# Will this change to a Trainium2 kernel pass its check?

The kernel runs 3 model parts in a row (switch, bloom560, glmedge) on the 8 cores of one Trainium2 chip. It is written with Tile and Bass and kept as a source tree under src/, which a build step joins into one file. The check builds it, runs it in the instruction-level simulator with the race detector on, and compares the outputs with a reference. The source before the change passes.

## The change

~~~diff
--- a/src/bloom560/attention.py
+++ b/src/bloom560/attention.py
@@ -2,6 +2,9 @@
 from src.common.kernel import ACTF, ALU
 PHASES = ((0, 0), (1, 0), (0, 1), (1, 1))
 SLOTS = 4
+V = (slice(0, 128), slice(2, 130))
+OWN = (slice(0, 64), slice(63, 127))
+SUM = (64, 127)
 class Phase:
     def __init__(self, k, x, t):
         self.k, self.x, self.t = k, x, t
@@ -69,16 +72,16 @@
             k.act.wait(nc.tensor, t["sent", self.x - 2])
         k.act.wait(nc.tensor, t["exp", s])
         for i in range(first, 4 * c + 4):
-            out = a.bank(6 + self.x % 2)[:, 65 * (i - 4 * c) : 65 * (i - 4 * c) + 65]
+            out = a.bank(6 + self.x % 2)[:, 128 * (i - 4 * c) : 128 * (i - 4 * c) + 128]
             p = a.pt2[:, s % SLOTS, 128 * (i - first) : 128 * (i - first) + 128]
-            last = nc.tensor.matmul(out, p, a.v2[:, j, self.h, :], start=j == 0 and i == first, stop=i == j, skip_group_check=True)
+            last = nc.tensor.matmul(out, p, a.v2[:, j, V[self.h]], start=j == 0 and i == first, stop=i == j, skip_group_check=True)
         t["mix", s] = t["mixed", self.x] = k.pe(last)
     def finish(self):
         k, a, nc, v, dve, bank = self.k, self.k.a, self.k.nc, self.k.nc.vector, self.k.dve, 6 + self.x % 2
-        out = a.bank(bank)[:, 0:260].rearrange("p (u e) -> p u e", u=4)
+        out = a.bank(bank).rearrange("p (u e) -> p u e", u=4)
         k.pe.wait(v, self.t["mixed", self.x])
-        dve.wait(v, dve(v.reciprocal(a.rec2[:, 0:4], out[:, :, 64])))
-        dve.wait(nc.tensor, dve(v.tensor_tensor(a.nat2[:], out[:, :, 0:64], a.rec2[:, 0:4].unsqueeze(2).broadcast_to([128, 4, 64]), op=ALU.mult)))
+        dve.wait(v, dve(v.reciprocal(a.rec2[:, 0:4], out[:, :, SUM[self.h]])))
+        dve.wait(nc.tensor, dve(v.tensor_tensor(a.nat2[:], out[:, :, OWN[self.h]], a.rec2[:, 0:4].unsqueeze(2).broadcast_to([128, 4, 64]), op=ALU.mult)))
         turned = a.bank(bank, dtype=BF)[0:64, 0:512]
         for u in range(4):
             last = nc.tensor.transpose(turned[:, 128 * u : 128 * u + 128], a.nat2[:, u, :], a.ident[:])
--- a/src/bloom560/plan.py
+++ b/src/bloom560/plan.py
@@ -9,7 +9,7 @@
     **stack(
         A0,
         ("y0b", [768], BF), ("z2", [768], BF), ("z2t", [2, 6, 64], BF), ("qa2", [1024], BF), ("ka2", [1024], BF), ("qb2", [1024], BF), ("kb2", [1024], BF),
-        ("vt2", [1024], BF), ("v2", [8, 2, 65], BF), ("pt2", [4, 512], BF), ("nat2", [4, 64], BF), end=A0 + 22_016,
+        ("vt2", [1024], BF), ("v2", [8, 130], BF), ("pt2", [4, 512], BF), ("nat2", [4, 64], BF), end=A0 + 22_016,
     ),
     **stack(A0 + 22_016, ("zall2_0", [8, 6, 64], BF), ("zall2_1", [8, 6, 64], BF), ("mix2", [8, 128], BF), ("got2", [8, 128], BF)),
     **stack(A0 + 22_016, ("hid2", [32, 128], BF), ("h3t", [8, 128], BF), ("z3", [1024], BF)),
--- a/src/bloom560/prepare.py
+++ b/src/bloom560/prepare.py
@@ -14,7 +14,7 @@
     k.dve.wait(v, tick)
     v.memset(a.ka2[64:66, :], 1.0)
     v.memset(a.kb2[0:2, :], 1.0)
-    k.dve(v.memset(a.v2[:, :, :, 64:65], 1.0))
+    k.dve(v.memset(a.v2[:, :, 64::65], 1.0))
 def alongside(k):
     a, g, v, s, pool, dve, act = k.a, k.nc.gpsimd, k.nc.vector, k.nc.scalar, k.pool, k.dve, k.act
     ints = a.alibi2[:, 1, :].bitcast(a.counti.dtype)
--- a/src/bloom560/qkv.py
+++ b/src/bloom560/qkv.py
@@ -24,6 +24,6 @@
     for i in range(4):
         last = nc.tensor.transpose(vt[:, 128 * i : 128 * i + 128], a.vt2[:, 512 * c + 128 * i : 512 * c + 128 * i + 128], a.ident[:])
     pe.wait(s, pe(last))
-    t["v"] = k.act, k.act(s.copy(a.v2[:, 4 * c : 4 * c + 4, :, 0:64], vt.rearrange("p (i h e) -> p i h e", i=4, h=2)))
+    t["v"] = k.act, k.act(s.copy(a.v2[:, 4 * c : 4 * c + 4, :].rearrange("p i (h e) -> p i h e", h=2)[:, :, :, 0:64], vt.rearrange("p (i h e) -> p i h e", i=4, h=2)))
     return t
 
--- a/src/bloom560/sections.py
+++ b/src/bloom560/sections.py
@@ -1,6 +1,6 @@
 from src.bloom560 import attention, front, load, mlp, outproj, prepare, qkv
 from src.common.norm import LN_EXP
-from src.common.order import section
+from src.common.order import finished, section
 from src.common.warm import warm
 from src.glmedge import front as glm_front
 from src.glmedge import load as glm_load
@@ -11,13 +11,15 @@
         k, "bloom_norm",
         pe="ps comb back_in ident z2 vrows wraw2 ba2 wext2 bx2 zeros",
         act="ps y0b mv2 z2t",
-        dve="ps y0b st2 mv2 z2 z2t cols bias2 qa2 qb2 ka2 kb2 v2",
+        dve="ps y0b st2 mv2 z2 cols bias2 qa2 qb2 ka2 kb2 v2",
     ):
         prepare.biases(k)
         warm(k, 6, 6)
         front.norm(k, *combine.combine(k))
+        finished(k, k.dve, "z2t")
         prepare.pad(k)
 def attend(k):
+    nc = k.nc
     with section(
         k, "bloom_attention",
         pe="ps ident wqkv2 zall2_0 zall2_1 vt2 qa2 qb2 ka2 kb2 cc2 future pt2 v2 nat2 zeros",
@@ -26,11 +28,16 @@
         pool="strip3 odd3",
     ):
         glm_front.constants(k)
-        load.load_up(k, (2, 7))
-        load.load_row_biases(k)
-        load.load_down(k, range(2, 7))
-        warm(k, 3, 30)
-        attention.attention(k, lambda c: qkv.project(k, c))
+        def project(c):
+            ticks = qkv.project(k, c)
+            if c:
+                k.pe.wait(nc.sync, k.pe.n)
+                load.load_up(k, (2, 7))
+                load.load_row_biases(k)
+                load.load_down(k, range(2, 5))
+            return ticks
+        warm(k, 3, 20)
+        attention.attention(k, project)
 def feed(k):
     nc = k.nc
     with section(
@@ -39,7 +46,7 @@
         act="ps mv2 shift2 z3 h3t gm2f bm2f hid2 cols y1b r3",
         dve="ps st2 mv2 shift2 z3 h3t gm2f bm2f y1b junk3 r3 odd3 odd3r odd3h x4own strip3 own3 g3 g3f w3g w3u",
     ):
-        late = load.load_down(k, (7,))
+        late = load.load_down(k, (5, 6, 7))
         gain = glm_load.load_gain(k)
         warm(k, 2, 12)
         ticks = outproj.project(k)
--- a/src/common/exchange.py
+++ b/src/common/exchange.py
@@ -22,16 +22,18 @@
             masks = [get_cc_xor_peer_info(arm.logical ^ r, r, node_id_4=arm.node_id_4).peer_dma_mask for r in range(1, 8)]
             cc.wait_inc(cc.sems[0], sum(mask.bit_count() for mask in masks), acquire=[every])
             store()
-def rows_to_rank0(k, tile, out):
+def rows_to_rank0(k, tile, every, out):
     sync, n = k.nc.sync, tile.shape[1]
-    every = k.nc.dram_tensor(f"{tile.display_name}_all", [8, 128, n], BF)
-    rows = out[:, :].rearrange("(b r j) f -> r b j f", b=4, r=8)
+    through_hbm = every is None
+    every = every if every is not None else k.nc.dram_tensor(f"{tile.display_name}_all", [8, 128, n], BF)
+    rows = out[:, :].rearrange("(b r j) f -> b j r f", b=4, r=8)
     def store():
         for b in range(4):
-            sync.dma_start(out=rows[0, b, :, :], in_=tile[32 * b : 32 * b + 32, :])
-        for r in range(1, 8):
-            sync.dma_start(out=rows[r, :, :, :], in_=every[r, :, :].rearrange("(b j) f -> b j f", b=4))
-    to_rank0(k, tile, every[:, :, :], lambda rank: every[rank, :, :], store)
+            sync.dma_start(out=rows[b, :, 0, :], in_=tile[32 * b : 32 * b + 32, :])
+            part = every[1:, 32 * b : 32 * b + 32, :].rearrange("r j f -> j r f") if through_hbm else every[32 * b : 32 * b + 32, 1:, :]
+            sync.dma_start(out=rows[b, :, 1:, :], in_=part)
+    place = (lambda rank: every[rank, :, :]) if through_hbm else (lambda rank: every[:, rank, :])
+    to_rank0(k, tile, every[:, :, :], place, store)
 def columns_to_rank0(k, tile, every, out):
     n = tile.shape[1]
     def store():
--- a/src/common/order.py
+++ b/src/common/order.py
@@ -13,19 +13,21 @@
             self.seen[engine] = tick
     def reset(self):
         self.n, self.seen = 0, {}
+def finished(k, counter, *names):
+    k.early.setdefault((counter.sem, counter.n), []).extend(getattr(k.a, x)[:] for x in names)
 @contextmanager
 def section(k, name, **uses):
     counters = dict(pe=k.pe, act=k.act, dve=k.dve, pool=k.pool)
     for c in counters.values():
         c.reset()
     k.stream.reset()
-    done = {}
+    k.early, done = {}, {}
     with k.tc.tile_critical(name=name, done=done):
         yield
         for which, names in uses.items():
             c = counters[which]
             assert c.n, (name, which)
             done.setdefault((c.sem, c.n), []).extend(getattr(k.a, x)[:] for x in names.split())
-        for key, tensors in k.stream.done.items():
+        for key, tensors in (*k.early.items(), *k.stream.done.items()):
             done.setdefault(key, []).extend(tensors)
 
--- a/src/glmedge/plan.py
+++ b/src/glmedge/plan.py
@@ -3,7 +3,7 @@
     **stack(WO2, ("w3g", [2, 8, 768], BF), ("w3u", [2, 8, 768], BF), end=A0 + 22_016),
     **stack(WU2, ("wd3", [6, 2048], BF)),
     **stack(A0 + 22_016, ("part3", [8, 256], BF), ("parts3", [8, 256], BF)),
-    **stack(WU2 + 24_576, ("y2all", [8, 256], BF)),
+    **stack(WU2 + 24_576, ("y2all", [8, 256], BF), ("y1all", [8, 1024], BF)),
     **stack(A0 + 30_208, ("hid3", [6, 128], BF), ("gate3", [768], F32), ("y2b", [256], BF), ("junk3", [512], BF), ("x4own", [8, 16], BF), end=A0 + 38_400),
     **stack(A0 + 45_088, ("x4", [8, 8, 16], BF)),
     **stack(
--- a/src/schedule.py
+++ b/src/schedule.py
@@ -14,12 +14,12 @@
         exchange(k, [(a.back_in[:], a.back[:])], rearrange=ROWS, sizes=dict(j=16))
         bloom.begin(k)
         exchange(k, [(out[:], a.z2t[:, c, :, :]) for c, out in enumerate((a.zall2_0, a.zall2_1))], repeat="R p k t -> S p R k t")
-        rows_to_rank0(k, a.y0b, k.outs[0])
         bloom.attend(k)
         exchange(k, [(a.got2[:], a.mix2[:])], rearrange=HEADS)
+        rows_to_rank0(k, a.y0b, None, k.outs[0])
         bloom.feed(k)
         exchange(k, [(a.x4[:], a.x4own[:])], repeat="R p k m -> S p R k m")
-        rows_to_rank0(k, a.y1b, k.outs[1])
+        rows_to_rank0(k, a.y1b, a.y1all, k.outs[1])
         glm.feed(k)
         exchange(k, [(a.parts3[:], a.part3[:])], rearrange="R p S f -> S p R f")
         glm.finish(k)
--- a/src/switch/experts.py
+++ b/src/switch/experts.py
@@ -22,9 +22,9 @@
     for c, tick in ready:
         c.wait(nc.tensor, tick)
     for m in range(FT):
-        out, cols = a.bank(5 + m % 2), slice(128 * m, 128 * m + 128)
-        if m >= 2:
-            dve.wait(nc.tensor, ticks[m - 2])
+        out, cols = a.bank((5, 6, 4, 7)[m % 4]), slice(128 * m, 128 * m + 128)
+        if m >= 4:
+            dve.wait(nc.tensor, ticks[m - 4])
         chain(nc, out[:, 0:SLOTS], ((a.w_e_gate[:, t, cols], a.hc[:, t, :]) for t in range(KT)))
         tick = pe(chain(nc, out[:, 256 : 256 + SLOTS], ((a.w_e_up[:, t, cols], a.hc[:, t, :]) for t in range(KT))))
         pe.wait(s, tick)
~~~

## Review

The diff alters attention PSUM layout, the v2 layout, DMA placement around attention, the y0b and y1b output paths, the early completion of z2t, and the bank rotation in the experts. How do the phases of src/bloom560/attention.py use the PSUM banks, and which waits guard each bank before the mix matmul writes it?

~~~text
$ cat -n src/bloom560/attention.py | sed -n '1,80p'
1	from src.common.arena import BF
2	from src.common.kernel import ACTF, ALU
3	PHASES = ((0, 0), (1, 0), (0, 1), (1, 1))
4	SLOTS = 4
5	class Phase:
6	    def __init__(self, k, x, t):
7	        self.k, self.x, self.t = k, x, t
8	        self.h, self.c = PHASES[x]
9	        self.q, self.key = (k.a.qb2, k.a.kb2) if self.h else (k.a.qa2, k.a.ka2)
10	        self.tiles, self.keys = range(4 * self.c, 4 * self.c + 4), range(4 * self.c + 4)
11	    def slot(self):
12	        s = self.t["s1"]
13	        self.t["s1"] += 1
14	        if ("read", s - 2) in self.t:
15	            counter, tick = self.t["read", s - 2]
16	            counter.wait(self.k.nc.tensor, tick)
17	        return s, self.k.a.bank(2 * (s % 2), 2)
18	    def score(self, i):
19	        k, a, nc = self.k, self.k.a, self.k.nc
20	        n, (s, out) = 128 * i + 128, self.slot()
21	        for x in range(0, n, 512):
22	            last = nc.tensor.matmul(out[:, x : min(n, x + 512)], self.q[:, 128 * i : 128 * i + 128], self.key[:, x : min(n, x + 512)], start=True, stop=True)
23	        k.pe.wait(nc.vector, k.pe(last))
24	        self.t["read", s] = k.dve, k.dve(nc.vector.tensor_tensor_reduce(
25	            out=out[:, 0:n], in0=out[:, 0:n], in1=a.alibi2[:, self.h, 1024 - n : 1024], scale=-1.0, scalar=3.0e38,
26	            op0=ALU.add, op1=ALU.min, accum_out=a.negm2[:, self.h, i : i + 1],
27	        ))
28	    def terms(self):
29	        a, v, h, dve = self.k.a, self.k.nc.vector, self.h, self.k.dve
30	        own = slice(self.tiles[0], self.tiles[-1] + 1)
31	        dve.wait(v, dve.n)
32	        dve.wait(v, dve(v.tensor_tensor(a.negm2[:, h, own], a.negm2[:, h, own], a.slr2[:, h, own], op=ALU.subtract)))
33	        dve.wait(v, dve(v.tensor_copy(a.cc2[:, h, own, 0], a.negm2[:, h, own])))
34	        self.t["terms", self.x] = dve(v.tensor_tensor(a.cc2[:, h, own, 1], a.negm2[:, h, own], a.cc2[:, h, own, 0], op=ALU.subtract))
35	    def rows(self):
36	        k, a, nc = self.k, self.k.a, self.k.nc
37	        k.dve.wait(nc.tensor, self.t["terms", self.x])
38	        s, out = self.slot()
39	        for i in self.tiles:
40	            last = nc.tensor.matmul(out[0:2, 128 * (i % 4) : 128 * (i % 4) + 128], a.cc2[:, self.h, i, :], a.ident[:], start=True, stop=True)
41	        k.pe.wait(nc.scalar, k.pe(last))
42	        at = 0 if self.h else 64
43	        tick = k.act(nc.scalar.copy(self.q[at : at + 2, 512 * self.c : 512 * self.c + 512], out[0:2, 0:512]))
44	        self.t["read", s] = k.act, tick
45	        self.t["rows", self.x] = tick
46	    def weigh(self, j):
47	        k, a, nc, t, c = self.k, self.k.a, self.k.nc, self.t, self.c
48	        s = t["s2"]
49	        t["s2"] += 1
50	        lo = max(128 * j, 512 * c)
51	        n = 512 * c + 512 - lo
52	        if j == 0:
53	            k.act.wait(nc.tensor, t["rows", self.x])
54	        if s >= 2:
55	            k.act.wait(nc.tensor, t["exp", s - 2])
56	        out, diagonal = a.bank(4 + s % 2)[:, 0:n], 128 * j >= 512 * c
57	        last = nc.tensor.matmul(out, self.key[:, 128 * j : 128 * j + 128], self.q[:, lo : lo + n], start=True, stop=not diagonal)
58	        if diagonal:
59	            last = nc.tensor.matmul(out[:, 0:128], a.ident[:], a.future[:], start=False, stop=True)
60	        k.pe.wait(nc.scalar, k.pe(last))
61	        if s >= SLOTS:
62	            k.pe.wait(nc.scalar, t["mix", s - SLOTS])
63	        t["exp", s] = k.act(nc.scalar.activation(a.pt2[:, s % SLOTS, 0:n], out, ACTF.Exp, bias=a.slr2[:, self.h, j : j + 1]))
64	        self.t[self.x, j] = s
65	    def mix(self, j):
66	        k, a, nc, t, c = self.k, self.k.a, self.k.nc, self.t, self.c
67	        s, first = t[self.x, j], max(j, 4 * c)
68	        if j == 0 and self.x >= 2:
69	            k.act.wait(nc.tensor, t["sent", self.x - 2])
70	        k.act.wait(nc.tensor, t["exp", s])
71	        for i in range(first, 4 * c + 4):
72	            out = a.bank(6 + self.x % 2)[:, 65 * (i - 4 * c) : 65 * (i - 4 * c) + 65]
73	            p = a.pt2[:, s % SLOTS, 128 * (i - first) : 128 * (i - first) + 128]
74	            last = nc.tensor.matmul(out, p, a.v2[:, j, self.h, :], start=j == 0 and i == first, stop=i == j, skip_group_check=True)
75	        t["mix", s] = t["mixed", self.x] = k.pe(last)
76	    def finish(self):
77	        k, a, nc, v, dve, bank = self.k, self.k.a, self.k.nc, self.k.nc.vector, self.k.dve, 6 + self.x % 2
78	        out = a.bank(bank)[:, 0:260].rearrange("p (u e) -> p u e", u=4)
79	        k.pe.wait(v, self.t["mixed", self.x])
80	        dve.wait(v, dve(v.reciprocal(a.rec2[:, 0:4], out[:, :, 64])))
~~~

Lines 65 to 75 show the mix in bank 6 + x % 2, with start set for j == 0 and i == first, the wait on sent of phase x - 2 and the wait on exp. Which loads, waits and section uses surround the attention in src/bloom560/sections.py before the change?

~~~text
$ cat -n src/bloom560/sections.py | sed -n '1,56p'
1	from src.bloom560 import attention, front, load, mlp, outproj, prepare, qkv
2	from src.common.norm import LN_EXP
3	from src.common.order import section
4	from src.common.warm import warm
5	from src.glmedge import front as glm_front
6	from src.glmedge import load as glm_load
7	from src.glmedge import mlp as glm_mlp
8	from src.switch import combine
9	def begin(k):
10	    with section(
11	        k, "bloom_norm",
12	        pe="ps comb back_in ident z2 vrows wraw2 ba2 wext2 bx2 zeros",
13	        act="ps y0b mv2 z2t",
14	        dve="ps y0b st2 mv2 z2 z2t cols bias2 qa2 qb2 ka2 kb2 v2",
15	    ):
16	        prepare.biases(k)
17	        warm(k, 6, 6)
18	        front.norm(k, *combine.combine(k))
19	        prepare.pad(k)
20	def attend(k):
21	    with section(
22	        k, "bloom_attention",
23	        pe="ps ident wqkv2 zall2_0 zall2_1 vt2 qa2 qb2 ka2 kb2 cc2 future pt2 v2 nat2 zeros",
24	        act="ps bias2 qa2 ka2 qb2 vt2 v2 slr2 pt2 mix2",
25	        dve="ps bias2 qb2 kb2 alibi2 negm2 slr2 cc2 rec2 nat2",
26	        pool="strip3 odd3",
27	    ):
28	        glm_front.constants(k)
29	        load.load_up(k, (2, 7))
30	        load.load_row_biases(k)
31	        load.load_down(k, range(2, 7))
32	        warm(k, 3, 30)
33	        attention.attention(k, lambda c: qkv.project(k, c))
34	def feed(k):
35	    nc = k.nc
36	    with section(
37	        k, "bloom_mlp",
38	        pe="ps zeros ones brow2 ident y0b got2 wo2 z3 h3t hid2 y1b odd3h " + " ".join(f"wu2_{i} wd2_{i}" for i in range(8)),
39	        act="ps mv2 shift2 z3 h3t gm2f bm2f hid2 cols y1b r3",
40	        dve="ps st2 mv2 shift2 z3 h3t gm2f bm2f y1b junk3 r3 odd3 odd3r odd3h x4own strip3 own3 g3 g3f w3g w3u",
41	    ):
42	        late = load.load_down(k, (7,))
43	        gain = glm_load.load_gain(k)
44	        warm(k, 2, 12)
45	        ticks = outproj.project(k)
46	        k.pe.wait(nc.sync, ticks[1])
47	        loaded = glm_load.load_gate_up(k) | {"g": gain}
48	        ready = outproj.norm(k, ticks)
49	        glm_front.own_rows(k)
50	        gelu = mlp.up(k, ready)
51	        k.pe.wait(nc.sync, k.pe.n)
52	        glm_load.load_down(k)
53	        nc.scalar.preload_act_table_set(LN_EXP)
54	        glm_mlp.fold(k, loaded)
55	        done = mlp.down(k, gelu, late)
56	        glm_front.turn(k, *glm_front.round_rows(k, done))
~~~

The sections file shows loads before the warm-up. Where does src/bloom560/plan.py place each tile, and which tiles share bytes?

~~~text
$ cat -n src/bloom560/plan.py | sed -n '1,23p'
1	from src.common.arena import A0, BF, F32, W0, WD2, WO2, WQ2, WU2, stack
2	PLAN = {
3	    **{f"wd2_{c}": (WD2 + 8192 * c, [4, 1024], BF) for c in range(8)},
4	    **{f"wu2_{c}": (WU2 + 8192 * c, [4096], BF) for c in range(8)},
5	    **stack(WO2, ("wo2", [8, 1024], BF)),
6	    **stack(WQ2, ("wraw2", [3, 6, 128], BF), ("wqkv2", [6, 3, 128], BF), end=A0),
7	    **stack(WU2 + 16_384, ("wext2", [3, 6, 128], BF), end=WU2 + 21_504),
8	    **stack(W0 + 57_344, ("alibi2", [2, 1024], F32), end=WU2),
9	    **stack(
10	        A0,
11	        ("y0b", [768], BF), ("z2", [768], BF), ("z2t", [2, 6, 64], BF), ("qa2", [1024], BF), ("ka2", [1024], BF), ("qb2", [1024], BF), ("kb2", [1024], BF),
12	        ("vt2", [1024], BF), ("v2", [8, 2, 65], BF), ("pt2", [4, 512], BF), ("nat2", [4, 64], BF), end=A0 + 22_016,
13	    ),
14	    **stack(A0 + 22_016, ("zall2_0", [8, 6, 64], BF), ("zall2_1", [8, 6, 64], BF), ("mix2", [8, 128], BF), ("got2", [8, 128], BF)),
15	    **stack(A0 + 22_016, ("hid2", [32, 128], BF), ("h3t", [8, 128], BF), ("z3", [1024], BF)),
16	    **stack(A0 + 38_944, ("y1b", [1024], BF), ("brow2", [2, 1024], BF), end=A0 + 45_088),
17	    **stack(
18	        A0 + 47_136,
19	        ("slope2", [2], BF), ("ga2", [6], BF), ("ba2", [6], BF), ("gx2", [6], BF), ("bx2", [6], BF), ("ga2f", [6], F32), ("gx2f", [6], F32),
20	        ("gm2", [8], BF), ("bm2", [8], BF), ("gm2f", [8], F32), ("bm2f", [8], F32), ("slr2", [2, 8], F32), ("negm2", [2, 8], F32),
21	        ("cc2", [2, 8, 2], BF), ("rec2", [8], F32), ("bias2", [4], F32), ("st2", [4, 6], F32), ("mv2", [2], F32), ("shift2", [1], F32), end=A0 + 48_160,
22	    ),
23	}
~~~

Where does src/glmedge/plan.py place wd3, y2all and the others, so that the new y1all can be located?

~~~text
$ cat -n src/glmedge/plan.py | sed -n '1,15p'
1	from src.common.arena import A0, BF, F32, WO2, WU2, stack
2	PLAN = {
3	    **stack(WO2, ("w3g", [2, 8, 768], BF), ("w3u", [2, 8, 768], BF), end=A0 + 22_016),
4	    **stack(WU2, ("wd3", [6, 2048], BF)),
5	    **stack(A0 + 22_016, ("part3", [8, 256], BF), ("parts3", [8, 256], BF)),
6	    **stack(WU2 + 24_576, ("y2all", [8, 256], BF)),
7	    **stack(A0 + 30_208, ("hid3", [6, 128], BF), ("gate3", [768], F32), ("y2b", [256], BF), ("junk3", [512], BF), ("x4own", [8, 16], BF), end=A0 + 38_400),
8	    **stack(A0 + 45_088, ("x4", [8, 8, 16], BF)),
9	    **stack(
10	        A0 + 38_400,
11	        ("own3", [128], BF), ("odd3", [16], BF), ("odd3r", [16], F32), ("odd3h", [2, 16], BF), ("r3", [2], F32), ("g3", [2, 8], BF), ("g3f", [2, 8], F32),
12	        end=A0 + 38_944,
13	    ),
14	    **stack(A0 + 48_160, ("strip3", [240], BF)),
15	}
~~~

The plans put y1all after y2all, so from WU2 + 28672 for 16384 bytes, across wu2_3 to wu2_5. How does src/common/exchange.py order the remote sends, the output stores and their waits before the change?

~~~text
$ cat -n src/common/exchange.py | sed -n '1,40p'
1	from concourse import mybir
2	from concourse.replica_groups import get_cc_xor_peer_info
3	from src.common.arena import BF
4	from src.common.kernel import CORES
5	def exchange(k, parts, **pattern):
6	    with k.tc.collective(replica_groups=CORES, shared_outs=[out for out, _ in parts], sems=len(parts) + 1) as cc:
7	        for (out, in_), sem in zip(parts, cc.sems):
8	            inc = cc.remote_dma_broadcast_einops(out, in_, remote_sem=sem, local_sem=cc.sems[-1], **pattern)
9	            cc.wait_inc(sem, inc, acquire=[out])
10	            cc.wait_inc(cc.sems[-1], k.nc.gpsimd.remote_dma_broadcast_local_sem_inc, acquire_for_writing=[in_], block_collective=True)
11	def to_rank0(k, tile, every, place, store):
12	    tc = k.tc
13	    with tc.collective(replica_groups=CORES, shared_outs=[every], sems=1, stream="outputs") as cc:
14	        for arm in tc.SwitchCoreId([mybir.EngineType.Pool, mybir.EngineType.SP], n=128):
15	            rank = arm.logical % 8
16	            if rank:
17	                peer = get_cc_xor_peer_info(arm.logical, rank, node_id_4=arm.node_id_4)
18	                route = dict(pid=peer.peer_pid, routing_id=peer.peer_routing_id, dma_engine_mask=peer.peer_dma_mask)
19	                cc.remote_dma(place(rank), tile[:], remote_sem=cc.sems[0], **route)
20	                continue
21	            cc.wait_entry_barrier(synchronizes=[])
22	            masks = [get_cc_xor_peer_info(arm.logical ^ r, r, node_id_4=arm.node_id_4).peer_dma_mask for r in range(1, 8)]
23	            cc.wait_inc(cc.sems[0], sum(mask.bit_count() for mask in masks), acquire=[every])
24	            store()
25	def rows_to_rank0(k, tile, out):
26	    sync, n = k.nc.sync, tile.shape[1]
27	    every = k.nc.dram_tensor(f"{tile.display_name}_all", [8, 128, n], BF)
28	    rows = out[:, :].rearrange("(b r j) f -> r b j f", b=4, r=8)
29	    def store():
30	        for b in range(4):
31	            sync.dma_start(out=rows[0, b, :, :], in_=tile[32 * b : 32 * b + 32, :])
32	        for r in range(1, 8):
33	            sync.dma_start(out=rows[r, :, :, :], in_=every[r, :, :].rearrange("(b j) f -> b j f", b=4))
34	    to_rank0(k, tile, every[:, :, :], lambda rank: every[rank, :, :], store)
35	def columns_to_rank0(k, tile, every, out):
36	    n = tile.shape[1]
37	    def store():
38	        k.nc.sync.dma_start(out=out[:, 0:n], in_=tile[:])
39	        k.nc.sync.dma_start(out=out[:, n:], in_=every[:, 1:, :].rearrange("p r f -> p (r f)"))
40	    to_rank0(k, tile, every[:], lambda rank: every[:, rank, :], store)
~~~

In the plans w3g and w3u end at A0 + 22016 over y0b. What are the offsets in src/common/arena.py, and how does it register overlapping tiles?

~~~text
$ cat -n src/common/arena.py | sed -n '1,35p'
1	from concourse import mybir
2	BF, F32, I32 = mybir.dt.bfloat16, mybir.dt.float32, mybir.dt.int32
3	SIZE = {BF: 2, F32: 4, I32: 4}
4	BYTES = 210_944
5	W0 = 0
6	WD2, WU2, WO2, WQ2 = 0, 65_536, 131_072, 147_456
7	A0 = 158_208
8	C0 = 206_848
9	def nbytes(free, dtype):
10	    n = SIZE[dtype]
11	    for x in free:
12	        n *= x
13	    return n
14	class Arena:
15	    def __init__(self, tc, *plans):
16	        nc = tc.nc
17	        nc.alloc_sbuf_tensor("arena", [128, BYTES], mybir.dt.uint8)
18	        base = nc.sbuf_base - BYTES
19	        self.plan = {}
20	        for plan in plans:
21	            for name, (offset, free, dtype) in plan.items():
22	                assert name not in self.plan and offset % 32 == 0 and offset + nbytes(free, dtype) <= BYTES, name
23	                self.plan[name] = (offset, free, dtype)
24	                setattr(self, name, nc.alloc_sbuf_tensor_at(name, [128, *free], dtype, offset=base + offset))
25	        self.ps = nc.alloc_psum_tensor("ps", [128, 4096], F32)
26	    def bank(self, b, n=1, dtype=F32):
27	        view = self.ps[:, 512 * b : 512 * (b + n)]
28	        return view if dtype == F32 else view.bitcast(dtype)
29	def stack(base, *items, end=BYTES):
30	    plan, at = {}, base
31	    for name, free, dtype in items:
32	        plan[name] = (at, free, dtype)
33	        at += -(-nbytes(free, dtype) // 32) * 32
34	    assert at <= end, (items[-1][0], at, end)
35	    return plan
~~~

From arena.py, 131072 + 2 * 24576 = 180224, so w3u spans 155648 to 180224 and covers y0b at 158208. Which banks does src/switch/experts.py use in its loops, and which waits guard banks 4 and 7?

~~~text
$ cat -n src/switch/experts.py | sed -n '1,69p'
1	from src.common.kernel import ACTF, ALU, chain
2	from src.switch.config import FT, KT, SLOTS
3	from src.switch.outproj import WIDE
4	def compaction(k):
5	    nc, a, pe = k.nc, k.a, k.pe
6	    ticks = []
7	    for bank, tiles in ((2, (0, 1)), (3, (2, 3)), (4, (4,)), (7, (5,))):
8	        outs = {t: a.bank(bank)[:, 256 * (t % 2) : 256 * (t % 2) + SLOTS] for t in tiles}
9	        for t in tiles:
10	            last = chain(nc, outs[t], ((a.sent_in[:, h, t::KT], a.compact[:, h, 0:SLOTS]) for h in range(2)))
11	        on_act = bank in (2, 4)
12	        eng, c = (nc.scalar, k.act) if on_act else (nc.vector, k.dve)
13	        pe.wait(eng, pe(last))
14	        for t in tiles:
15	            scale = a.gm1f[:, t : t + 1]
16	            ins = nc.scalar.activation(a.hc[:, t, :], outs[t], ACTF.Copy, scale=scale) if on_act else nc.vector.tensor_scalar_mul(a.hc[:, t, :], outs[t], scale)
17	            ticks.append((c, c(ins)))
18	    return ticks
19	def gate_up(k, ready, aside):
20	    nc, a, pe, dve, v, s = k.nc, k.a, k.pe, k.dve, k.nc.vector, k.nc.scalar
21	    ticks = []
22	    for c, tick in ready:
23	        c.wait(nc.tensor, tick)
24	    for m in range(FT):
25	        out, cols = a.bank(5 + m % 2), slice(128 * m, 128 * m + 128)
26	        if m >= 2:
27	            dve.wait(nc.tensor, ticks[m - 2])
28	        chain(nc, out[:, 0:SLOTS], ((a.w_e_gate[:, t, cols], a.hc[:, t, :]) for t in range(KT)))
29	        tick = pe(chain(nc, out[:, 256 : 256 + SLOTS], ((a.w_e_up[:, t, cols], a.hc[:, t, :]) for t in range(KT))))
30	        pe.wait(s, tick)
31	        if m >= 2:
32	            dve.wait(s, ticks[m - 2])
33	        k.act.wait(v, k.act(s.activation(a.relu1[:, m % 2, :], out[:, 0:SLOTS], ACTF.Relu)))
34	        ticks.append(dve(v.tensor_tensor(a.hid1[:, m, 0:SLOTS], a.relu1[:, m % 2, :], out[:, 256 : 256 + SLOTS], op=ALU.mult)))
35	        next(aside, None)
36	    return ticks
37	def down(k, hid, zeros):
38	    nc, a, pe = k.nc, k.a, k.pe
39	    k.pool.wait(nc.tensor, zeros)
40	    done = []
41	    for (lo, hi), low, high in zip(WIDE, (2, 3), (4, 7)):
42	        first, second = a.bank(low)[:, 0 : hi - lo], a.bank(high)[:, 0 : hi - lo]
43	        for m in range(FT):
44	            k.dve.wait(nc.tensor, hid[m])
45	            last = nc.tensor.matmul(first, a.hid1[:, m, 0:128], a.w_e_down[:, m, lo:hi], start=m == 0, stop=m == FT - 1)
46	        pe.wait(nc.scalar, pe(last))
47	        done.append((k.act, k.act(nc.scalar.copy(a.eo[:, 0, lo:hi], first))))
48	        for m in range(FT):
49	            part = second[64 * (m % 2) : 64 * (m % 2) + 64, :]
50	            last = nc.tensor.matmul(part, a.hid1[:, m, 128:192], a.w_e_down[:, m, lo:hi], start=m < 2, stop=m >= FT - 2)
51	        pe.wait(nc.vector, pe(last))
52	        done.append((k.dve, k.dve(nc.vector.tensor_copy(a.eo[:, 1, lo:hi], second))))
53	    return done
54	def expand(k, hid, done):
55	    nc, a, pe, dve = k.nc, k.a, k.pe, k.dve
56	    dve.wait(nc.tensor, hid[FT - 1])
57	    for (lo, hi), ready, banks in zip(WIDE, (done[:2], done[2:]), ((5, 6), (3, 3))):
58	        for c, tick in ready:
59	            c.wait(nc.tensor, tick)
60	        for h in range(2):
61	            out = a.bank(banks[h])[:, (hi - lo) * h * (lo > 0) : (hi - lo) * (h * (lo > 0) + 1)]
62	            last = chain(nc, out, ((a.expand[:, s, h, :], a.eo[:, s, lo:hi]) for s in range(2)))
63	            if lo == 0:
64	                eng, c, copy = (nc.vector, dve, nc.vector.tensor_copy) if h else (nc.scalar, k.act, nc.scalar.copy)
65	                pe.wait(eng, pe(last))
66	                c(copy(a.back[:, h, lo:hi], out))
67	        if lo:
68	            pe.wait(nc.scalar, pe(last))
69	            k.act(nc.scalar.copy(a.back[:, :, lo:hi], a.bank(3).rearrange("p (h f) -> p h f", h=2)))
~~~

experts.py waits for the ready ticks at lines 22 and 23. How does src/bloom560/mlp.py wait for the late down-projection chunks, and is the wait keyed on chunk numbers 5 and 6 as well as 7?

~~~text
$ cat -n src/bloom560/mlp.py | sed -n '1,35p'
1	from src.bloom560.config import FT, KT
2	from src.bloom560.outproj import HALVES, row_bias
3	from src.common.columns import turned
4	from src.common.kernel import ACTF
5	def up(k, ready):
6	    nc, a, pe, act, s = k.nc, k.a, k.pe, k.act, k.nc.scalar
7	    ticks = []
8	    for g in range(FT // 4):
9	        bank = a.bank(3 + g % 4)
10	        if g >= 4:
11	            act.wait(nc.tensor, ticks[g - 4])
12	        for m in range(4 * g, 4 * g + 4):
13	            for t in range(KT):
14	                if g == 0:
15	                    ready[t][0].wait(nc.tensor, ready[t][1])
16	                w = getattr(a, f"wu2_{t}")
17	                last = nc.tensor.matmul(bank[:, 128 * (m % 4) : 128 * (m % 4) + 128], w[:, 128 * m : 128 * m + 128], a.h3t[:, t, :], start=t == 0, stop=t == KT - 1)
18	        pe.wait(s, pe(last))
19	        for m in range(4 * g, 4 * g + 4):
20	            last = s.activation(a.hid2[:, m, :], bank[:, 128 * (m % 4) : 128 * (m % 4) + 128], ACTF.Gelu_apprx_tanh, bias=turned(a, "bloom560_b_up", m))
21	        ticks.append(act(last))
22	    return ticks
23	def down(k, ticks, late):
24	    nc, a = k.nc, k.a
25	    done = []
26	    for lo, hi in HALVES:
27	        row_bias(k, 1, lo)
28	        for m in range(FT):
29	            k.act.wait(nc.tensor, ticks[m // 4])
30	            if lo == 0 and m % 4 == 0 and m // 4 in late:
31	                nc.tensor.wait_ge(*late[m // 4])
32	            w = getattr(a, f"wd2_{m // 4}")
33	            last = nc.tensor.matmul(a.ps[:, lo:hi], a.hid2[:, m, :], w[:, m % 4, lo:hi], start=False, stop=m == FT - 1, skip_group_check=True)
34	        done.append(k.pe(last))
35	    return done
~~~

mlp.py waits on any chunk in late. Where does lib/concourse define collective, remote_dma, tile_critical and the entry barrier?

~~~text
$ grep -rnE 'def (collective|remote_dma\w*|tile_critical|wait_entry_barrier|wait_inc|SwitchCoreId|manual_schedule)|class \w*(Collective|Critical)\w*' lib/concourse
(library or docs, not printed)
~~~

What do the documents say about the done map and the start flag of a matmul?

~~~text
$ grep -rnE 'local_sem|acquire_for_writing|stream=|done=|zero region|pending.zero|entry barrier|remote_dma\(' docs
(library or docs, not printed)
~~~

The greps pointed to lines 118 to 160 of docs/trainium-docs/programming-models/02-tile.md for sections with done, to 02-psum.md for what a start clears, and to lib/concourse/tile.py lines 1108, 1200 and 2266. What do a section's entry, its done map and its resources promise in the Tile page?

~~~text
$ cat -n docs/trainium-docs/programming-models/02-tile.md | sed -n '114,175p'
(library or docs, not printed)
~~~

By the Tile page, in a section with done=, Tile orders an instruction of the body behind preceding work on the tensors that it accesses; at the body's edges, tensors that alloc_sbuf_tensor_at put on shared bytes under different names are ordered as if they overlapped. How does remote_dma at line 1108 of lib/concourse/tile.py record the source tile's read and its local completion?

~~~text
$ cat -n lib/concourse/tile.py | sed -n '1108,1142p'
(library or docs, not printed)
~~~

By tile.py lines 1108 to 1139, Tile assigns the completion that releases the source, unless the call names a local_sem. The ring size was not read. Does the check of the changed kernel agree with a pass?

## Verdict

1. Attention: 4 * 128 = 512 F32 columns fill one bank. Head 1 reads v2 columns 2 to 129, so its values sit at 63 to 126 and its sum at 127. A start clears the has_written bits, not the data, of the whole bank in the quadrants that the matmul writes (02-psum.md), and the sent wait of x - 2 stays. Closed.
2. Experts: compaction's ticks are awaited at experts.py lines 22 and 23; down reaches bank 4 after every hid[m]. The wait m - 4 matches four banks, and line 32 still guards relu1. Closed.
3. Loads: wd2_5 and wd2_6 move to feed, where mlp.py lines 30 and 31 wait for any chunk in late. The sync wait uses ticks PE reaches without these loads. Closed.
4. The weightiest: w3u, 155648 to 180224, covers y0b at 158208, now sent right before feed. The remote_dma call names no local_sem, so it gets a Tile completion semaphore; w3u and y0b are placed by alloc_sbuf_tensor_at under different names, and feed's section has done=, so Tile orders the body's load behind the earlier access to y0b. Closed by those rules.
5. y1all, WU2 + 28672 to 45056, covers wu2_3 to wu2_5. These are published at feed's last PE tick, which the entry barrier likely awaits as for y2all; wd3 ends at WU2 + 24576.
6. Open: slot ring size and the hoisting of ready signals were not read.

Forecast: passes.

## The check

~~~text
tile_stack_switch_bloom560_glmedge.py: 38 modules, 1495 lines
Relative error of output 0 in the simulator: 4.050e-03
Relative error of output 1 in the simulator: 6.750e-03
Relative error of output 2 in the simulator: 8.001e-03
1 passed
~~~

## What the pass rests on

The check passed, with relative errors 4.050e-03, 6.750e-03 and 8.001e-03 for the three outputs, though a pass does not show which guard carried it. The place of finished in begin decides which dve value publishes z2t. If it stands ahead of front.norm, does the send of z2t still wait for the dve copy of front.py line 22?

The finished call after front.norm publishes z2t at the dve tick of the second copy in front.py line 22. That value is what orders the zall2 exchange after dve's half of z2t; act's final tick covers the other half. Called ahead of front.norm, it records a dve tick from before that copy, left by prepare.biases. With that value listed, nothing makes the send wait for the copy's tick, so the remote send should read z2t with no order against dve's copy, and the race detector should name the two accesses.

~~~diff
--- a/src/bloom560/sections.py
+++ b/src/bloom560/sections.py
@@ -15,8 +15,8 @@
     ):
         prepare.biases(k)
         warm(k, 6, 6)
+        finished(k, k.dve, "z2t")
         front.norm(k, *combine.combine(k))
-        finished(k, k.dve, "z2t")
         prepare.pad(k)
 def attend(k):
     nc = k.nc
~~~

The check should fail with a data race: the race detector should report the remote send of z2t in the zall2 exchange against the dve copy of src/bloom560/front.py line 22, which no awaited value covers.

~~~text
tile_stack_switch_bloom560_glmedge.py: 38 modules, 1495 lines
E   concourse.bass_interp.WorkerRaceCondition: Worker process crashed during simulation: 1 (exit code 1), 2 (exit code 1), 4 (exit code 1), 6 (exit code 1), 7 (exit code 1), 8 (exit code 1)
E   Worker 1 raised bass_rust.RaceCondition: Single-core race (core 0)
E   READ(timed_kernel/z2t_193) without proper synchronization with prior op WRITE(timed_kernel/z2t_193) which is DVE instruction #141, but this READ is only synchronized with DVE instructions through #140.
E   Prior Instruction I-1731 : DVE TensorCopy wait:S[pe]>=91 out=[dt.bfloat16@timed_kernel/z2t_193_set+192:[[768, 128], [64, 3], [384, 2], [1, 64]]] in=[dt.bfloat16@ps_set+3072:[[8192, 128], [1, 384]]]  update:S[dve]++1 layer=timed_kernel
E   Current Instruction I-1746 :  PL RemoteDMABroadcastHostgenTriggerAnt wait:S[monotonic_255]>=R[Pool_monotonic_255_cnt] out=[dt.bfloat16@timed_kernel/zall2_0_202_set:[[3072, 128], [1, 3072]]] in=[dt.bfloat16@timed_kernel/z2t_193_set:[[768, 128], [1, 384]]] contiguous_bytes=768 remote_sem=127 remote_sem_name=collective_6_88 local_sem_update=SyncUpdate(sync_type='semaphore', id=121, ant_name='collective_0_88', update_mode='sem-add-imm', update_value=16, update_reg=None) src_stride_d=0 src_stride_i=262144 src_stride_j=0 dst_stride_s=768 dst_stride_i=262144 dst_stride_j=0 dim_i=128 dim_j=1 dst_shared=False cce=0 cce_dtype=0 replica_group_size=8 port_peer_only=False  layer=timed_kernel
E   Prior WRITE AP: PhysicalAccessPattern(ap=[[768, 128], [64, 3], [384, 2], [1, 64]], offset=192, dtype=dt.bfloat16, dynamic_ap_info=None, memref='timed_kernel/z2t_193', memsetref='timed_kernel/z2t_193_set', shape_register=None, bass_ap=None)
E   Current READ AP: PhysicalAccessPattern(ap=[[768, 128], [1, 384]], offset=0, dtype=dt.bfloat16, dynamic_ap_info=None, memref='timed_kernel/z2t_193', memsetref='timed_kernel/z2t_193_set', shape_register=None, bass_ap=None)
E   Shadow view of prior WRITE:1068
E   Shadow view of current READ:1076
E   Prior Instruction Traceback:
E     File "test_sim_stack_switch_bloom560_glmedge.py", line 1161, in test_tile_stack_switch_bloom560_glmedge
E       _rtest()
E     File "test_sim_stack_switch_bloom560_glmedge.py", line 867, in test_tile_stack_switch_bloom560_glmedge
E       _ret = tile_stack_switch_bloom560_glmedge_kernel(tc, ins, outs)
E     File "src/main.py:29, in tile_stack_switch_bloom560_glmedge_kernel
E       schedule__run(k)
E     File "src/schedule.py:15, in schedule__run
E       bloom560_sections__begin(k)
E     File "src/bloom560/sections.py:19, in bloom560_sections__begin
E       bloom560_front__norm(k, *switch_combine__combine(k))
E     File "src/bloom560/front.py:22, in bloom560_front__norm
E       counter(copy(out, zt.rearrange("p (k c j) -> p k c j", k=3, c=2)))
E   Current Instruction Traceback:
E     File "test_sim_stack_switch_bloom560_glmedge.py", line 1161, in test_tile_stack_switch_bloom560_glmedge
E       _rtest()
E     File "test_sim_stack_switch_bloom560_glmedge.py", line 867, in test_tile_stack_switch_bloom560_glmedge
E       _ret = tile_stack_switch_bloom560_glmedge_kernel(tc, ins, outs)
E     File "src/main.py:29, in tile_stack_switch_bloom560_glmedge_kernel
E       schedule__run(k)
E     File "src/schedule.py:16, in schedule__run
E       common_exchange__exchange(k, [(out[:], a.z2t[:, c, :, :]) for c, out in enumerate((a.zall2_0, a.zall2_1))], repeat="R p k t -> S p R k t")
E     File "src/common/exchange.py:8, in common_exchange__exchange
E       inc = cc.remote_dma_broadcast_einops(out, in_, remote_sem=sem, local_sem=cc.sems[-1], **pattern)
E     File "concourse/tile.py", line 989, in remote_dma_broadcast_einops
E     File "concourse/bass.py", line 830, in remote_dma_broadcast_einops
E   caused by RuntimeError: in instruction I-1746: OpDebugInfo(OpDebugInfoData { op_name: None, tensorizer_id: None, filename: Some("tile_stack_switch_bloom560_glmedge.py"), lineno: Some(128), bass_funcname: Some("common_exchange__exchange"), kernel_name: Some("test_tile_stack_switch_bloom560_glmedge:timed_kernel"), 
E   (The other workers' errors are in this exception's `raised`, and on stderr.)
1 failed
~~~

## Why

In src/bloom560/sections.py the changed begin calls finished after front.norm, so z2t is listed at a dve value that includes DVE's copy of src/bloom560/front.py line 22, and at act's final value. The zall2 exchange then sends z2t, and the check passes. With finished moved ahead of front.norm, worker 1 raised RaceCondition: the send's read of z2t was synchronized with DVE through instruction #140, while the copy was #141. That run bears out this one order; the runs do not isolate the bank rotation in src/switch/experts.py, the moved loads, the y0b and y1b outputs or the attention layout. Across these versions, z2t was sent without a reported race where its listed dve value came at or after the tick of DVE's copy, and raced where that value came before it.

Read before the verdict: src/bloom560/attention.py:1-80, src/bloom560/sections.py:1-56, src/bloom560/plan.py:1-23, src/glmedge/plan.py:1-15, src/common/exchange.py:1-40, src/common/arena.py:1-35, src/switch/experts.py:1-69, src/bloom560/mlp.py:1-35, docs/trainium-docs/programming-models/02-tile.md:114-175, lib/concourse/tile.py:1108-1142.
